# Will this change to a Trainium2 kernel pass its check?

The kernel runs 3 model parts in a row (unet, rnnt, qwen05) on the 8 cores of one Trainium2 chip. It is written with Tile and Bass and kept as a source tree under src/, which a build step joins into one file. The check builds it, runs it in the instruction-level simulator with the race detector on, and compares the outputs with a reference. The source before the change passes.

## The change

~~~diff
--- a/src/qwen05/fold.py
+++ b/src/qwen05/fold.py
@@ -1,8 +1,10 @@
 from src.common import order
 from src.qwen05 import config as cf
-def run(k, p, h):
+from src.qwen05 import norm
+def run(k, p, h, normed=True):
     nc, pair = k.nc, k.arena.pairs[1]
-    with order.section(k, pe=[p.fold, *h.parts, pair], dve=[pair, h.x]) as s:
+    act = {"act": [h.x, h.sq, h.norm]} if normed else {}
+    with order.section(k, pe=[p.fold, *h.parts, pair], dve=[pair, h.x], **act) as s:
         for i in range(2):
             for b in range(2):
                 ps, cols = pair[0 : cf.ROWS, b, 0 : cf.WIDE], slice(b * cf.WIDE, (b + 1) * cf.WIDE)
@@ -10,4 +12,6 @@
                 if i:
                     s.dve.wait(s.pe, s.pe.up(mm))
                     s.dve.up(nc.vector.tensor_add(h.x[:, cols], ps, h.x[:, cols]))
+        if normed:
+            norm.squares(k, s, h, (1, 2))
 
--- a/src/qwen05/layer.py
+++ b/src/qwen05/layer.py
@@ -10,8 +10,8 @@
 FIRST, LAST = slice(0, 3), slice(3, 5)
 def run(k, p, weights, during):
     a, b = p.halves
-    norm.run(k, p, a, 0)
-    norm.run(k, p, b, 0)
+    norm.run(k, p, a, 0, fresh=True)
+    norm.run(k, p, b, 0, fresh=True)
     for i, w in enumerate(weights):
         if i == 0:
             columns.run(k, a)
@@ -38,7 +38,7 @@
         columns.run(k, b)
         up.run(k, p, b, w, FIRST)
         during(i, "third")
-        fold.run(k, p, a)
+        fold.run(k, p, a, normed=i == 0)
         if i == 0:
             norm.run(k, p, a, 2)
         else:
@@ -49,6 +49,6 @@
         if i == 0:
             columns.run(k, a)
         down.run(k, b, w, 1)
-    fold.run(k, p, b)
+    fold.run(k, p, b, normed=False)
     finish.run(k, b)
 
--- a/src/qwen05/mixed.py
+++ b/src/qwen05/mixed.py
@@ -2,9 +2,10 @@
 from src.common import order
 from src.common import turn
 from src.qwen05 import config as cf
+from src.qwen05 import norm
 def run(k, h, w):
     nc, bank, turned, pair, n = k.nc, k.arena.pairs[2][:, 0, :], k.arena.pairs[2], k.arena.pairs[1], cf.ROWS
-    with order.section(k, pe=[h.mixes, h.mixt, w.o, k.c.ident, turned, pair], dve=[turned, pair, h.mixt, h.x]) as s:
+    with order.section(k, pe=[h.mixes, h.mixt, w.o, k.c.ident, turned, pair], act=[h.x, h.sq, h.norm], dve=[turned, pair, h.mixt, h.x]) as s:
         s.dve.wait(s.pe, s.pe.up(turn.blocks(k, bank, [h.mixes[:, r, :] for r in range(cf.HEADS)], n)))
         s.pe.wait(s.dve, s.dve.up(nc.vector.tensor_copy(h.mixt[:].rearrange("p r t -> p (r t)"), turn.view(bank, 128, n * cf.HEADS))))
         outs = [pair[0:n, b, 0 : cf.WIDE] for b in range(2)]
@@ -13,4 +14,5 @@
             cols = slice(b * cf.WIDE, (b + 1) * cf.WIDE)
             s.dve.wait(s.pe, done[b])
             s.dve.up(nc.vector.tensor_add(h.x[:, cols], outs[b], h.x[:, cols]))
+        norm.squares(k, s, h, (2, 3))
 
--- a/src/qwen05/norm.py
+++ b/src/qwen05/norm.py
@@ -3,42 +3,43 @@
 from src.common import roots
 from src.qwen05 import config as cf
 ALU, ACTF = mybir.AluOpType, mybir.ActivationFunctionType
+def squares(k, s, h, ready=(0, 0)):
+    for b in range(2):
+        cols = slice(b * cf.WIDE, (b + 1) * cf.WIDE)
+        s.act.wait(s.dve, ready[b])
+        s.act.up(k.nc.scalar.activation(out=h.sq[:, cols], in_=h.x[:, cols], func=ACTF.Square, accum_out=h.norm[:, b : b + 1]))
 class Beside:
     def __init__(self, k, p, h, gain):
         self.k, self.p, self.h, self.gain = k, p, h, gain
-        self.act, self.dve, self.pool = [h.x, h.sq, h.norm], [h.x, h.norm, p.gains], [h.norm, k.c.neg_half]
-    def step(self, s, n):
-        if n == 0:
-            self.count = square(self.k, s, self.h)
-        elif n == 1:
-            self.count = root(self.k, s, self.h, self.count)
-        elif n == 2:
-            scale(self.k, s, self.p, self.h, self.gain, self.count)
+        self.act, self.dve, self.pool = [], [h.x, h.norm, p.gains], [h.norm, k.c.neg_half]
+    def step(self, s, step):
+        v, h, n = self.k.nc.vector, self.h, self.h.norm
+        if step == 1:
+            s.dve.wait(s.dve, s.dve.up(v.tensor_scalar(out=n[:, 2:3], in0=n[:, 0:1], scalar1=1.0 / cf.C, scalar2=cf.EPS, op0=ALU.mult, op1=ALU.add)))
+            s.pool.wait(s.dve, s.dve.up(v.tensor_scalar(out=n[:, 3:4], in0=n[:, 1:2], scalar1=1.0 / cf.C, scalar2=n[:, 2:3], op0=ALU.mult, op1=ALU.add)))
+            self.rooted = roots.inverse(self.k, s, n[:, 4:5], n[:, 3:4])
+        elif step == 2:
+            s.dve.wait(s.pool, self.rooted)
+            done = s.dve.up(v.scalar_tensor_tensor(out=h.h[:], in0=h.x[:], scalar=n[:, 4:5], in1=self.p.gains[:, self.gain, :], op0=ALU.mult, op1=ALU.mult))
+            s.finished(s.dve, done, h.h)
 class Nothing:
-    act = dve = pool = ()
-    def step(self, s, n):
+    dve = pool = ()
+    def step(self, s, step):
         pass
 def section(k, other, pe, act, dve):
     pool = {"pool": other.pool} if other.pool else {}
-    return order.section(k, pe=pe, act=[*act, *other.act], dve=[*dve, *other.dve], **pool)
-def square(k, s, h):
-    return s.act.up(k.nc.scalar.activation(out=h.sq[:], in_=h.x[:], func=ACTF.Square, accum_out=h.norm[:, 0:1]))
-def root(k, s, h, squared):
-    n = h.norm[:]
-    s.dve.wait(s.act, squared)
-    s.pool.wait(s.dve, s.dve.up(k.nc.vector.tensor_scalar(out=n[:, 1:2], in0=n[:, 0:1], scalar1=1.0 / cf.C, scalar2=cf.EPS, op0=ALU.mult, op1=ALU.add)))
-    return roots.inverse(k, s, n[:, 2:3], n[:, 1:2])
-def scale(k, s, p, h, gain, rooted):
-    s.dve.wait(s.pool, rooted)
-    n = s.dve.up(k.nc.vector.scalar_tensor_tensor(out=h.h[:], in0=h.x[:], scalar=h.norm[:, 2:3], in1=p.gains[:, gain, :], op0=ALU.mult, op1=ALU.mult))
-    s.finished(s.dve, n, h.h)
+    return order.section(k, pe=pe, act=act, dve=[*dve, *other.dve], **pool)
 def send(k, h):
     for i, out in enumerate(h.hrows):
         k.x.gather(out[:], h.h[16 * i : 16 * i + 16, :], "R s c -> S (R s) c")
-def run(k, p, h, gain):
+def run(k, p, h, gain, fresh=False):
     alone = Beside(k, p, h, gain)
-    with order.section(k, act=alone.act, dve=alone.dve, pool=alone.pool) as s:
-        for n in range(3):
-            alone.step(s, n)
+    act = {"act": [h.x, h.sq, h.norm]} if fresh else {}
+    with order.section(k, dve=alone.dve, pool=alone.pool, **act) as s:
+        if fresh:
+            squares(k, s, h)
+            s.dve.wait(s.act, s.act.n)
+        for step in (1, 2):
+            alone.step(s, step)
     send(k, h)
 
~~~

## Review

The diff moves the squares of the norm out of norm.Beside into fold.run and mixed.run and changes calls in src/qwen05/layer.py. The question here is in which order layer.py calls norm.run, fold.run, mixed.run and the sections that carry a Beside, and for which half and layer each runs.

~~~text
$ cat -n src/qwen05/layer.py | sed -n '1,56p'
1	from src.qwen05 import columns
2	from src.qwen05 import down
3	from src.qwen05 import finish
4	from src.qwen05 import fold
5	from src.qwen05 import heads
6	from src.qwen05 import mixed
7	from src.qwen05 import norm
8	from src.qwen05 import project
9	from src.qwen05 import up
10	FIRST, LAST = slice(0, 3), slice(3, 5)
11	def run(k, p, weights, during):
12	    a, b = p.halves
13	    norm.run(k, p, a, 0)
14	    norm.run(k, p, b, 0)
15	    for i, w in enumerate(weights):
16	        if i == 0:
17	            columns.run(k, a)
18	            during(i, "columns")
19	        project.run(k, p, a, w)
20	        if i:
21	            fold.run(k, p, b)
22	            norm.run(k, p, b, 2 * i)
23	        heads.run(k, p, a)
24	        columns.run(k, b)
25	        project.run(k, p, b, w)
26	        mixed.run(k, a, w)
27	        heads.run(k, p, b, norm.Beside(k, p, a, 2 * i + 1))
28	        k.table("Silu")
29	        columns.run(k, a)
30	        up.run(k, p, a, w, FIRST)
31	        during(i, "first")
32	        mixed.run(k, b, w)
33	        norm.run(k, p, b, 2 * i + 1)
34	        up.run(k, p, a, w, LAST)
35	        during(i, "second")
36	        for t in range(2):
37	            down.run(k, a, w, t)
38	        columns.run(k, b)
39	        up.run(k, p, b, w, FIRST)
40	        during(i, "third")
41	        fold.run(k, p, a)
42	        if i == 0:
43	            norm.run(k, p, a, 2)
44	        else:
45	            finish.run(k, a)
46	        up.run(k, p, b, w, LAST)
47	        k.table("Exp")
48	        down.run(k, b, w, 0)
49	        if i == 0:
50	            columns.run(k, a)
51	        down.run(k, b, w, 1)
52	    fold.run(k, p, b)
53	    finish.run(k, b)
~~~

The lines show fold.run(b) at 21 before norm.run at 22, mixed.run(a) at 26 before heads.run with Beside at 27, mixed.run(b) at 32 before norm.run at 33. Line 27 passes Beside into heads.run, so the question is how heads.py steps it and which engine lists it merges.

~~~text
$ cat -n src/qwen05/heads.py | sed -n '1,60p'
1	from src.common import attend
2	from src.common import order
3	from src.qwen05 import config as cf
4	from src.qwen05 import norm
5	def items(p, h):
6	    out = []
7	    for n in range(4):
8	        j, t = n % 2, h.tiles[1 - n // 2]
9	        rows, own = slice(j * cf.HEAD, (j + 1) * cf.HEAD), 128 * (t % 2 + 1)
10	        keys = [(0, cf.HALF * f.g, f.k[rows, :]) for f in p.halves[: h.g]] + [(0, cf.HALF * h.g, h.k[rows, 0:own])]
11	        values = [p.halves[r // 2].v[:, r % 2, rows] for r in range(t + 1)]
12	        out.append(attend.Item(q=h.q[rows, t % 2 * 128 : t % 2 * 128 + 128], keys=keys, shape=(1, 128 * (t + 1)), masked=True, values=values, out=h.mix[t % 2][:, rows]))
13	    return out
14	def run(k, p, h, other=norm.Nothing()):
15	    pairs = k.arena.pairs
16	    known = [x for f in p.halves[: h.g + 1] for x in (f.k, f.v)]
17	    pe = [h.q, *known, p.mask, k.c.ident, *p.p, *p.pt, *pairs]
18	    with norm.section(k, other, pe, [*pairs[:3], h.soft, *p.p, *p.pt], [*pairs, h.soft, *p.pt]) as s:
19	        done = attend.run(k, s, items(p, h), p.p, p.pt, h.soft, p.mask[:], other.step)
20	        for t in range(2):
21	            s.finished(s.dve, done[3 - 2 * t], h.mix[t])
22	    if other.pool:
23	        norm.send(k, other.h)
24	    k.x.move([(h.mixes[16 * t : 16 * t + 16, :, :], h.mix[t][:]) for t in (1, 0)], rearrange="R (S s) d -> S s R d")
~~~

Lines 18 and 19 hand other.step to attend.run inside one section whose act list now lacks h.x, h.sq and h.norm. Hazards to weigh: step 0 no longer counts, step reads h.norm in a section without its act writer. The question is when attend.run, imported at line 1, calls the step and what values it passes.

~~~text
$ cat -n src/common/attend.py | sed -n '1,60p'
1	from typing import NamedTuple
2	from concourse import mybir
3	from src.common import matmul
4	from src.common import turn
5	from src.common.arena import BF16
6	ALU, ACTF, AX = mybir.AluOpType, mybir.ActivationFunctionType, mybir.AxisListType
7	class Item(NamedTuple):
8	    q: object
9	    keys: list
10	    shape: tuple
11	    masked: bool
12	    values: list
13	    out: object
14	def run(k, s, items, p, pt, soft, mask, beside=lambda s, step: None):
15	    nc, pairs, banks = k.nc, k.arena.pairs, k.arena.banks
16	    total = len(items)
17	    scored, peaks, exps, turned, copied, inverse, mixed, done = ([None] * total for _ in range(8))
18	    for step in range(total + 2):
19	        n = step
20	        if n < total:
21	            it, ps, rows = items[n], pairs[n % 2], items[n].q.shape[1]
22	            (count, width), w = it.shape, soft[0:rows, n, :]
23	            view = ps[0:rows, 0:count, 0:width]
24	            if n >= 2:
25	                s.pe.wait(s.act, exps[n - 2])
26	            for x, (b, at, keys) in enumerate(it.keys):
27	                more = it.masked and x == len(it.keys) - 1
28	                mm = nc.tensor.matmul(ps[0:rows, b, at : at + keys.shape[1]], lhsT=it.q, rhs=keys, start=True, stop=not more)
29	            if it.masked:
30	                mm = nc.tensor.matmul(ps[:, 0, width - 128 : width], lhsT=k.c.ident[:], rhs=mask, start=False, stop=True)
31	            scored[n] = s.pe.up(mm)
32	            s.dve.wait(s.pe, scored[n])
33	            peaks[n] = s.dve.up(nc.vector.tensor_reduce(out=w[:, 0:1], in_=view, axis=AX.XY, op=ALU.max, negate=True))
34	            s.act.wait(s.dve, peaks[n])
35	            if n >= 2:
36	                s.act.wait(s.pe, turned[n - 2])
37	            out = p[n % 2][0:rows, 0 : width * count].rearrange("p (b c) -> p b c", c=width)
38	            exps[n] = s.act.up(nc.scalar.activation(out=out, in_=view, func=ACTF.Exp, bias=w[:, 0:1], scale=1.0, accum_out=w[:, 1:2]))
39	        beside(s, step)
40	        n = step - 1
41	        if 0 <= n < total:
42	            it, ps, rows = items[n], banks(4 + n % 2).bitcast(BF16), items[n].q.shape[1]
43	            tiles, w = len(it.values), soft[0:rows, n, :]
44	            s.pe.wait(s.act, exps[n])
45	            if n >= 2:
46	                s.pe.wait(*copied[n - 2])
47	            turned[n] = s.pe.up(turn.blocks(k, banks(4 + n % 2), [p[n % 2][0:rows, r * 128 : r * 128 + 128] for r in range(tiles)], rows))
48	            s.dve.wait(s.act, exps[n])
49	            inverse[n] = s.dve.up(nc.vector.reciprocal(w[:, 2:3], w[:, 1:2]))
50	            line, copy = (s.dve, nc.vector.tensor_copy) if n % 3 == 1 else (s.act, nc.scalar.copy)
51	            line.wait(s.pe, turned[n])
52	            copied[n] = line, line.up(copy(pt[n % 2][:, 0 : tiles * rows], ps[:, 0 : tiles * rows]))
53	        n = step - 2
54	        if n >= 0:
55	            it, rows = items[n], items[n].q.shape[1]
56	            ps, w = banks(6 + n % 2)[0:rows, 0:64], soft[0:rows, n, :]
57	            if n >= 2:
58	                s.pe.wait(s.dve, done[n - 2])
59	            s.pe.wait(*copied[n])
60	            mixed[n] = s.pe.up(matmul.accumulate(k, ps, ((pt[n % 2][:, r * rows : r * rows + rows], v) for r, v in enumerate(it.values))))
~~~

The lines of heads.py show sections opened through norm.section, which returns order.section. The question is how order.section orders its tiles across sections, what counts s.act.wait, s.dve.wait and up keep, what s.finished does, and whether an engine may wait on a count of zero.

~~~text
$ cat -n src/common/order.py | sed -n '1,70p'
1	from contextlib import contextmanager
2	class Line:
3	    def __init__(self, tc, engine, name):
4	        self.engine, self.sem, self.n = engine, tc.alloc_semaphore(name), 0
5	    def up(self, inst):
6	        inst.then_inc(self.sem, 1)
7	        self.n += 1
8	        return self.n
9	    def wait(self, other, n):
10	        if n > 0:
11	            self.engine.wait_ge(other.sem, n)
12	    def own(self):
13	        self.wait(self, self.n)
14	class Lines:
15	    def __init__(self, tc):
16	        nc = tc.nc
17	        self.pe, self.act, self.dve = Line(tc, nc.tensor, "pe"), Line(tc, nc.scalar, "act"), Line(tc, nc.vector, "dve")
18	        self.pool = Line(tc, nc.gpsimd, "pool")
19	        self.early = []
20	    def finished(self, line, n, *tensors):
21	        self.early.append((line, n, tensors))
22	@contextmanager
23	def section(k, **uses):
24	    done, lines = {}, k.lines
25	    lines.early = []
26	    for name in uses:
27	        getattr(lines, name).n = 0
28	    with k.tc.tile_critical(done=done):
29	        yield lines
30	        for line, n, tensors in [(getattr(lines, e), getattr(lines, e).n, t) for e, t in uses.items()] + lines.early:
31	            done.setdefault((line.sem, n), []).extend(t[:] for t in tensors)
~~~

attend.py line 39 passes steps 0 to 5 for four items, so steps 1 and 2 run; order.py line 27 resets only listed lines. Open hazards: columns 3 and 4 of h.norm beyond its width, callers of removed names, lost act-to-dve order across sections, act semaphore counts. The question is how wide h.norm is and who uses the norm names.

~~~text
$ grep -rnE 'norm\b|\bsq\b|\.gains|\bgains=|roots\.inverse|def inverse|def section|tile_critical' src
src/qwen05/norm.py:9:        self.act, self.dve, self.pool = [h.x, h.sq, h.norm], [h.x, h.norm, p.gains], [h.norm, k.c.neg_half]
src/qwen05/norm.py:21:def section(k, other, pe, act, dve):
src/qwen05/norm.py:25:    return s.act.up(k.nc.scalar.activation(out=h.sq[:], in_=h.x[:], func=ACTF.Square, accum_out=h.norm[:, 0:1]))
src/qwen05/norm.py:27:    n = h.norm[:]
src/qwen05/norm.py:30:    return roots.inverse(k, s, n[:, 2:3], n[:, 1:2])
src/qwen05/norm.py:33:    n = s.dve.up(k.nc.vector.scalar_tensor_tensor(out=h.h[:], in0=h.x[:], scalar=h.norm[:, 2:3], in1=p.gains[:, gain, :], op0=ALU.mult, op1=ALU.mult))
src/qwen05/layer.py:7:from src.qwen05 import norm
src/qwen05/layer.py:13:    norm.run(k, p, a, 0)
src/qwen05/layer.py:14:    norm.run(k, p, b, 0)
src/qwen05/layer.py:22:            norm.run(k, p, b, 2 * i)
src/qwen05/layer.py:27:        heads.run(k, p, b, norm.Beside(k, p, a, 2 * i + 1))
src/qwen05/layer.py:33:        norm.run(k, p, b, 2 * i + 1)
src/qwen05/layer.py:43:            norm.run(k, p, a, 2)
src/qwen05/plan.py:16:        self.sq, self.norm = put(name("sq"), [cf.ROWS, cf.C], BF16), put(name("norm"), [cf.ROWS, 8], F32)
src/qwen05/plan.py:38:        self.gains = put("q_gains", [cf.ROWS, 4, cf.C], BF16)
src/qwen05/load.py:28:        loads.append(Load(p.gains, p.gains[:, n, :], ins[name][i].partition_broadcast(32)))
src/qwen05/heads.py:4:from src.qwen05 import norm
src/qwen05/heads.py:14:def run(k, p, h, other=norm.Nothing()):
src/qwen05/heads.py:18:    with norm.section(k, other, pe, [*pairs[:3], h.soft, *p.p, *p.pt], [*pairs, h.soft, *p.pt]) as s:
src/qwen05/heads.py:23:        norm.send(k, other.h)
src/common/stream.py:19:        with self.tc.tile_critical(done=done):
src/common/order.py:23:def section(k, **uses):
src/common/order.py:28:    with k.tc.tile_critical(done=done):
src/common/roots.py:2:def inverse(k, s, out, x):
src/common/groupnorm.py:25:    rstd = roots.inverse(k, s, w[:, 7:8], w[:, 6:7])
src/rnnt/project.py:20:        s.dve.wait(s.pool, roots.inverse(k, s, p.w[:, 1:2], p.w[:, 0:1]))
src/unet/plan.py:36:        self.norm = [self.stats, self.w, self.cols]
src/unet/norms.py:3:from src.common import groupnorm
src/unet/norms.py:18:    small = [*p.norm, k.arena.pairs[3], k.c.groups, k.c.zero_eps, k.c.ident, p.xs]
src/unet/norms.py:24:        groupnorm.stats(k, s, halves(ps), p)
src/unet/norms.py:27:        groupnorm.run(k, s, halves(ps), halves(p.h), p, p.col["g_r1"], p.col["b_r1"], ACTF.Silu, *fill(k, p, 0))
src/unet/norms.py:33:        groupnorm.stats(k, s, banks(pair), p)
src/unet/norms.py:34:        groupnorm.run(k, s, banks(pair), halves(p.h), p, p.col["g_r2"], p.col["b_r2"], ACTF.Silu, *fill(k, p, 1), pending=p.pend[:])
src/unet/norms.py:41:        groupnorm.stats(k, s, halves(p.x), p)
src/unet/norms.py:42:        groupnorm.run(k, s, halves(p.x), halves(p.h), p, p.col["g_at"], p.col["b_at"], ACTF.Identity, *fill(k, p, 2))
~~~

plan.py line 16 makes h.norm eight columns wide, so columns 3 and 4 exist, and in src/qwen05 the grep shows no other caller of the removed names. Order.py line 28 leans on tile_critical, so the question is where lib defines it and its done argument.

~~~text
$ grep -rnE 'tile_critical|done_|done:|done=|critical_' lib/concourse
(library or docs, not printed)
~~~

The grep points to tile_rust.pyi, where line 849 declares tile_critical and line 854 its done mapping. The question from order.py lines 28 to 31 is what a done entry promises for a tile listed under two engines, as h.x is under act and dve in the changed fold, and how counts restart.

~~~text
$ cat -n lib/concourse/tile_rust.pyi | sed -n '840,915p'
(library or docs, not printed)
~~~

Lines 849 to 855 of tile_rust.pyi give the signature only and do not say what done promises for a tile under two engines, nor how semaphore counts restart. The question is whether the docs state what tile_critical does with done, with entry order and with its semaphores.

~~~text
$ grep -rnE 'tile_critical|done=' docs
(library or docs, not printed)
~~~

The docs hits on critical sections and done in 02-tile.md include lines 118, 147 and 160, and show that a tile under several keys counts as finished when all are reached. The question is what the kernel must order itself inside the body, and which entry waits tiles give to engines.

~~~text
$ cat -n docs/trainium-docs/programming-models/02-tile.md | sed -n '132,172p'
(library or docs, not printed)
~~~

Lines 147 to 169 show that a tile under two keys needs both, and that order inside a body is the kernel's. Since plan.py line 16 places h.sq and h.norm through put, the question is whether those bytes are shared with h.mixt or another tile in use.

~~~text
$ cat -n src/qwen05/plan.py | sed -n '1,60p'
1	from src.common.arena import BF16, F32
2	from src.qwen05 import config as cf
3	class Weights:
4	    def __init__(self, k, i):
5	        put = k.arena.region(f"qwen weights {i}")
6	        self.layer = i
7	        self.q, self.k, self.v = (put(f"q{i}_w{n}", [128, 7, 128], BF16) for n in "qkv")
8	        self.o = put(f"q{i}_wo", [128, 7, cf.C], BF16)
9	        self.gate, self.up = put(f"q{i}_wg", [128, 7, cf.HID], BF16), put(f"q{i}_wu", [128, 7, cf.HID], BF16)
10	        self.down = put(f"q{i}_wd", [128, 5, cf.C], BF16)
11	class Half:
12	    def __init__(self, put, first, slots, g):
13	        self.g, self.tiles = g, (2 * g, 2 * g + 1)
14	        name = lambda n: f"q{'ab'[g]}_{n}"
15	        self.x, self.h = put(name("x"), [cf.ROWS, cf.C], F32), put(name("h"), [cf.ROWS, cf.C], BF16)
16	        self.sq, self.norm = put(name("sq"), [cf.ROWS, cf.C], BF16), put(name("norm"), [cf.ROWS, 8], F32)
17	        self.hrows = [first(name(f"hrows{t}"), [128, cf.C], BF16) for t in range(2)]
18	        self.ht = put(name("ht"), [128, 7, cf.HALF], BF16)
19	        self.raw = [put(name(f"raw{i}"), [128, cf.HALF], BF16) for i in range(2)]
20	        self.t1 = [put(name(f"t1{i}"), [128, cf.HALF], BF16) for i in range(2)]
21	        self.t2 = [put(name(f"t2{i}"), [128, cf.HALF], BF16) for i in range(2)]
22	        self.q, self.k = put(name("q"), [128, cf.HALF], BF16), put(name("k"), [128, cf.HALF], BF16)
23	        self.v = put(name("v"), [128, 2, 128], BF16)
24	        self.soft = put(name("soft"), [128, 4, 4], F32)
25	        self.mix = [put(name(f"mix{t}"), [128, 128], BF16) for t in range(2)]
26	        self.mixes, self.mixt = put(name("mixes"), [cf.ROWS, 8, 128], BF16), put(name("mixt"), [128, 7, cf.ROWS], BF16)
27	        self.hid = put(name("hid"), [128, 5, cf.HALF], BF16)
28	        self.part = [put(name(f"part{t}"), [128, cf.C], BF16) for t in range(2)]
29	        self.parts = [put(name(f"parts{t}"), [128, cf.C], BF16) for t in range(2)]
30	        self.slots = slots(name("slots"), [cf.ROWS, 8, cf.C], BF16)
31	        self.shared = [*self.hrows, self.mixes, *self.parts, self.slots]
32	class Plan:
33	    def __init__(self, k):
34	        put = k.arena.region("tables")
35	        self.mask, self.perm = put("q_mask", [128, 128], BF16), put("q_perm", [128, 128], BF16)
36	        self.same, self.fold = put("q_same", [128, 16], F32), put("q_fold", [128, 2, cf.ROWS], BF16)
37	        self.cos, self.sin = put("q_cos", [128, cf.T], BF16), put("q_sin", [128, cf.T], BF16)
38	        self.gains = put("q_gains", [cf.ROWS, 4, cf.C], BF16)
39	        self.bv = put("q_bv", [128, 2, 128], BF16)
40	        self.rows, self.cols = put("q_rows", [4, 128], BF16), put("q_cols", [128, 4], F32)
41	        put = k.arena.region("qwen work")
42	        self.angles = [put(f"q_angle{i}", [128, 4, 32], BF16) for i in range(2)]
43	        self.angles4 = [put(f"q_angle4{i}", [128, 4, 4, 32], BF16) for i in range(2)]
44	        self.p = [put(f"q_p{i}", [128, 512], BF16) for i in range(2)]
45	        self.pt = [put(f"q_pt{i}", [128, 512], BF16) for i in range(2)]
46	        self.sg = [put(f"q_sg{i}", [128, cf.HALF], F32) for i in range(2)]
47	        first, slots = k.arena.region("qwen first"), k.arena.region("qwen slots")
48	        self.halves = [Half(put, first, slots, g) for g in range(2)]
49	        self.shared = [t for h in self.halves for t in h.shared]
~~~

Plan.py lines 15 to 26 give h.sq, h.norm, h.x and h.mixt separate put results in one region, so no sharing among them is set there. The open hazard is the ready pairs (1, 2) and (2, 3) against the dve counts in fold and mixed, and whether two WIDE slices cover C. Which lines of src/qwen05 set these?

~~~text
$ grep -rnE 'WIDE|mm =|done = |done\[|dve\.up\(|^C\b|, C\b.*=|^def run\(k, (p, )?h' src/qwen05
src/qwen05/down.py:4:def run(k, h, w, i):
src/qwen05/down.py:8:            cols = slice(b * cf.WIDE, (b + 1) * cf.WIDE)
src/qwen05/down.py:10:            line.wait(s.pe, s.pe.up(matmul.accumulate(k, ps[:, b, 0 : cf.WIDE], terms)))
src/qwen05/down.py:11:            line.up(copy(h.part[i][:, cols], ps[:, b, 0 : cf.WIDE]))
src/qwen05/norm.py:29:    s.pool.wait(s.dve, s.dve.up(k.nc.vector.tensor_scalar(out=n[:, 1:2], in0=n[:, 0:1], scalar1=1.0 / cf.C, scalar2=cf.EPS, op0=ALU.mult, op1=ALU.add)))
src/qwen05/norm.py:33:    n = s.dve.up(k.nc.vector.scalar_tensor_tensor(out=h.h[:], in0=h.x[:], scalar=h.norm[:, 2:3], in1=p.gains[:, gain, :], op0=ALU.mult, op1=ALU.mult))
src/qwen05/norm.py:38:def run(k, p, h, gain):
src/qwen05/config.py:2:C = 896
src/qwen05/config.py:6:WIDE = 448
src/qwen05/tables.py:28:            s.dve.up(v.tensor_scalar_mul(p.cols[:, i : i + 1], p.cols[:, i : i + 1], 0.125))
src/qwen05/tables.py:31:                count = s.dve.up(v.tensor_scalar_mul(wide[:, :, b, :], src[:], float(signs[b % 2])))
src/qwen05/tables.py:35:                mm = nc.tensor.transpose(ps[:, i * 128 : i * 128 + 128], wide[:, i, :, :].rearrange("p b c -> p (b c)"), k.c.ident[:])
src/qwen05/tables.py:37:            s.dve.up(v.tensor_copy(out[:], ps[:, 0:512]))
src/qwen05/project.py:6:def run(k, p, h, w):
src/qwen05/project.py:19:            s.dve.up(v.tensor_mul(h.t1[j][:], h.raw[j][:], p.cos[:, at]))
src/qwen05/project.py:25:            s.dve.wait(s.dve, s.dve.up(v.tensor_mul(h.t2[r][:], swapped[:, r, 0 : cf.HALF], p.sin[:, at])))
src/qwen05/project.py:26:            s.dve.up(v.tensor_add((h.k if r else h.q)[:], h.t1[r][:], h.t2[r][:]))
src/qwen05/project.py:27:        s.dve.up(v.tensor_tensor(
src/qwen05/mixed.py:5:def run(k, h, w):
src/qwen05/mixed.py:9:        s.pe.wait(s.dve, s.dve.up(nc.vector.tensor_copy(h.mixt[:].rearrange("p r t -> p (r t)"), turn.view(bank, 128, n * cf.HEADS))))
src/qwen05/mixed.py:10:        outs = [pair[0:n, b, 0 : cf.WIDE] for b in range(2)]
src/qwen05/mixed.py:11:        done = [s.pe.up(mm) for mm in matmul.wide(k, outs, w.o, h.mixt, cf.HEADS, cf.WIDE)]
src/qwen05/mixed.py:13:            cols = slice(b * cf.WIDE, (b + 1) * cf.WIDE)
src/qwen05/mixed.py:14:            s.dve.wait(s.pe, done[b])
src/qwen05/mixed.py:15:            s.dve.up(nc.vector.tensor_add(h.x[:, cols], outs[b], h.x[:, cols]))
src/qwen05/columns.py:5:def run(k, h):
src/qwen05/fold.py:3:def run(k, p, h):
src/qwen05/fold.py:8:                ps, cols = pair[0 : cf.ROWS, b, 0 : cf.WIDE], slice(b * cf.WIDE, (b + 1) * cf.WIDE)
src/qwen05/fold.py:9:                mm = nc.tensor.matmul(ps, lhsT=p.fold[:, i, :], rhs=h.parts[i][:, cols], start=i == 0, stop=i == 1)
src/qwen05/fold.py:12:                    s.dve.up(nc.vector.tensor_add(h.x[:, cols], ps, h.x[:, cols]))
src/qwen05/up.py:6:def run(k, p, h, w, tiles):
src/qwen05/up.py:22:            s.dve.up(nc.vector.tensor_mul(h.hid[0:n, at, :], sg[0:n, :], ps[0:n, 1, 0 : cf.HALF]))
src/qwen05/finish.py:2:def run(k, h):
src/qwen05/finish.py:4:        s.dve.up(k.nc.vector.tensor_copy(h.h[:], h.x[:]))
src/qwen05/heads.py:14:def run(k, p, h, other=norm.Nothing()):
src/qwen05/heads.py:19:        done = attend.run(k, s, items(p, h), p.p, p.pt, h.soft, p.mask[:], other.step)
src/qwen05/heads.py:21:            s.finished(s.dve, done[3 - 2 * t], h.mix[t])
~~~

Fold.py lines 8 to 12 give dve counts 1 and 2, mixed.py lines 9 and 15 give 1 then 2 and 3, and config.py sets 448 and 896, so the pairs and columns fit. The new step in the diff gives tensor_scalar a float scalar1 beside a tile scalar2. Does lib/concourse/bass.py accept that mix?

~~~text
$ grep -rnE 'scalar2|def tensor_scalar\(|def lower_scalar|scalar1.*(isinstance|float|AP)|imm.*scalar1' lib/concourse/bass.py
(library or docs, not printed)
~~~

That grep printed a lower_scalar at bass.py line 1169 taking an AP, a float or an int, but did not show that tensor_scalar calls it for each scalar, so the mix stays open. The body of roots.inverse was not read either. The other hazards close on printed lines. Does the check on the changed kernel agree?

## Verdict

1. The change moves Square into fold.run and mixed.run, in two column slices; the two initial norms keep it in their own section. Beside keeps only its dve and pool steps.
2. Within a body: before, root waited on act's count. Now act waits for dve 1 and 2 in fold (fold.py line 12, i=1) and 2 and 3 in mixed (line 9 gives 1, line 15 gives 2 and 3). Each count follows the matching slice of h.x, so no slice is read early.
3. Across sections: apart from the two initial norms, act writes h.norm in one section and dve reads it in a later one. h.norm is listed under act, and 02-tile.md line 153 says that, with done=, Tile adds the wait. h.x, listed under act and dve, needs both values before an overwrite.
4. Counts: order.py lines 26 and 27 reset each listed line. Sections without squares neither list nor increment act for the norm; in heads, the act list of heads.py line 18 stays.
5. Order: layer.py puts fold or mixed before each consuming norm (21-22, 26-27, 32-33, 41-43); the two initial norms use fresh and wait for act. attend.py line 39 passes steps 1 and 2.
6. Memory and values: h.norm has 8 columns (plan.py line 16), and 2 x 448 = 896 covers C. The two sums are each divided by C and EPS enters once.
7. Open, and the weightiest risk: tensor_scalar with a float and a tile scalar, likely accepted. roots.inverse was not read; its arguments differ in columns only. The kernel likely passes.

Forecast: passes.

## The check

~~~text
tile_stack_unet_rnnt_qwen05.py: 49 modules, 1256 lines
Relative error of output 0 in the simulator: 2.677e-03
Relative error of output 1 in the simulator: 3.647e-03
Relative error of output 2 in the simulator: 4.148e-03
1 passed
~~~

## What the pass rests on

The check passed with output errors of 2.677e-03, 3.647e-03 and 4.148e-03, so the forecast agrees with it. Safety rests on the wait of act for dve in norm.squares, because 02-tile.md leaves the order inside a body to the kernel. Does the race detector report h.x once this wait is gone?

The line s.act.wait(s.dve, ready[b]) in norm.squares guards the read of h.x[:, cols] by Square on act against the tensor_add on dve that writes the same columns in the same body of fold.run or mixed.run. With done=, 02-tile.md leaves the order between the body's instructions to the kernel. Without the wait, act can read h.x while or before dve adds the projection, and no other printed wait in those two bodies orders the two, so the race detector should stop the run with a race on h.x.

~~~diff
--- a/src/qwen05/norm.py
+++ b/src/qwen05/norm.py
@@ -6,7 +6,7 @@
 def squares(k, s, h, ready=(0, 0)):
     for b in range(2):
         cols = slice(b * cf.WIDE, (b + 1) * cf.WIDE)
-        s.act.wait(s.dve, ready[b])
+        pass
         s.act.up(k.nc.scalar.activation(out=h.sq[:, cols], in_=h.x[:, cols], func=ACTF.Square, accum_out=h.norm[:, b : b + 1]))
 class Beside:
     def __init__(self, k, p, h, gain):
~~~

Data race: the build should go through, then the race detector should raise RaceCondition in the simulator between the Square on act and the tensor_add on dve over an x tile, likely first in mixed.run for half a.

~~~text
tile_stack_unet_rnnt_qwen05.py: 49 modules, 1256 lines
E   concourse.bass_interp.WorkerRaceCondition: Worker process crashed during simulation: 1 (exit code 1), 2 (exit code 1), 3 (exit code 1), 4 (exit code 1), 5 (exit code 1), 7 (exit code 1), 8 (exit code 1)
E   Worker 1 raised bass_rust.RaceCondition: Single-core race (core 0)
E   WRITE(timed_kernel/qa_x_215) without proper synchronization with prior op READ(timed_kernel/qa_x_215) which is Activation instruction #66, but this WRITE is only synchronized with Activation instructions through #65.
E   Prior Instruction I-2359 : ACT Activation wait:S[act]>=65 out=[dt.bfloat16@timed_kernel/qa_sq_217_set:[[896, 32], [1, 448]], dt.float32@timed_kernel/qa_norm_218_set:[[8, 32], [1, 1]]] in=[dt.float32@timed_kernel/qa_x_215_set:[[896, 32], [1, 448]], 0, 1, 0] func=ActivationFunctionType.Square  update:S[act]++1 layer=timed_kernel
E   Current Instruction I-2356 : DVE TensorTensor wait:S[pool]>=28 out=[dt.float32@timed_kernel/qa_x_215_set:[[896, 32], [1, 448]]] in=[dt.float32@banks1_set:[[1024, 32], [1, 448]], dt.float32@timed_kernel/qa_x_215_set:[[896, 32], [1, 448]]] op=AluOpType.add  update:S[dve]++1 layer=timed_kernel
E   Prior READ AP: PhysicalAccessPattern(ap=[[896, 32], [1, 448]], offset=0, dtype=dt.float32, dynamic_ap_info=None, memref='timed_kernel/qa_x_215', memsetref='timed_kernel/qa_x_215_set', shape_register=None, bass_ap=None)
E   Current WRITE AP: PhysicalAccessPattern(ap=[[896, 32], [1, 448]], offset=0, dtype=dt.float32, dynamic_ap_info=None, memref='timed_kernel/qa_x_215', memsetref='timed_kernel/qa_x_215_set', shape_register=None, bass_ap=None)
E   Shadow view of prior READ:1341
E   Shadow view of current WRITE:1341
E   Prior Instruction Traceback:
E     File "test_sim_stack_unet_rnnt_qwen05.py", line 1161, in test_tile_stack_unet_rnnt_qwen05
E       _rtest()
E     File "test_sim_stack_unet_rnnt_qwen05.py", line 867, in test_tile_stack_unet_rnnt_qwen05
E       _ret = tile_stack_unet_rnnt_qwen05_kernel(tc, ins, outs)
E     File "src/main.py:6, in tile_stack_unet_rnnt_qwen05_kernel
E       schedule__run(tc, ins, outs)
E     File "src/schedule.py:49, in schedule__run
E       qwen05_layer__run(k, q, w, in_qwen)
E     File "src/qwen05/layer.py:26, in qwen05_layer__run
E       qwen05_mixed__run(k, a, w)
E     File "src/qwen05/mixed.py:17, in qwen05_mixed__run
E       qwen05_norm__squares(k, s, h, (2, 3))
E     File "src/qwen05/norm.py:10, in qwen05_norm__squares
E       s.act.up(k.nc.scalar.activation(out=h.sq[:, cols], in_=h.x[:, cols], func=qwen05_norm__ACTF.Square, accum_out=h.norm[:, b : b + 1]))
E   Current Instruction Traceback:
E     File "test_sim_stack_unet_rnnt_qwen05.py", line 1161, in test_tile_stack_unet_rnnt_qwen05
E       _rtest()
E     File "test_sim_stack_unet_rnnt_qwen05.py", line 867, in test_tile_stack_unet_rnnt_qwen05
E       _ret = tile_stack_unet_rnnt_qwen05_kernel(tc, ins, outs)
E     File "src/main.py:6, in tile_stack_unet_rnnt_qwen05_kernel
E       schedule__run(tc, ins, outs)
E     File "src/schedule.py:49, in schedule__run
E       qwen05_layer__run(k, q, w, in_qwen)
E     File "src/qwen05/layer.py:26, in qwen05_layer__run
E       qwen05_mixed__run(k, a, w)
E     File "src/qwen05/mixed.py:16, in qwen05_mixed__run
E       s.dve.up(nc.vector.tensor_add(h.x[:, cols], outs[b], h.x[:, cols]))
E   caused by RuntimeError: in instruction I-2356: OpDebugInfo(OpDebugInfoData { op_name: None, tensorizer_id: None, filename: Some("tile_stack_unet_rnnt_qwen05.py"), lineno: Some(414), bass_funcname: Some("qwen05_mixed__run"), kernel_name: Some("test_tile_stack_unet_rnnt_qwen05:timed_kernel"), 
E   (The other workers' errors are in this exception's `raised`, and on stderr.)
1 failed
~~~

## Why

In the changed kernel, norm.squares puts Square on act into bodies of fold.run and mixed.run, and s.act.wait(s.dve, ready[b]) makes each slice follow the tensor_add on dve to the same columns of h.x. With done=, 02-tile.md leaves it to the kernel to order a tile_critical body's instructions against each other. With that wait removed, worker 1 raised RaceCondition on qa_x: the tensor_add at mixed.py line 16 wrote the first slice, which Square, called from line 17, had read without synchronization. This bears out the wait in mixed.run for half a; the runs do not isolate fold.run, or the order across sections on h.norm. In the mixed.run body of these runs, a wait of the reading engine on the writing engine's semaphore held, and removing the one in norm.squares gave a data race.

Read before the verdict: src/qwen05/layer.py:1-56, src/qwen05/heads.py:1-60, src/common/attend.py:1-60, src/common/order.py:1-70, lib/concourse/tile_rust.pyi:840-915, docs/trainium-docs/programming-models/02-tile.md:132-172, src/qwen05/plan.py:1-60.
